# Will this change to a Trainium2 kernel pass its check?

The kernel runs 4 model parts in a row (deberta, fastc, griffin, zamba) on the 8 cores of one Trainium2 chip. It is written with Tile and Bass and kept as a source tree under src/, which a build step joins into one file. The check builds it, runs it in the instruction-level simulator with the race detector on, and compares the outputs with a reference. The source before the change passes.

## The change

~~~diff
--- a/src/common/norms.py
+++ b/src/common/norms.py
@@ -5,15 +5,11 @@
 WARM_BANK, WARM = 3, 9
 def spans(first, last):
     return [Span("ln_stats", 24 * 3, first, last, copies=2), Span("ln_mv", 8, first, last, copies=2), Span("ln_rstd", 4, first, last, copies=2)]
-def rstd_of(k, var, n, eps, scale=1.0, on_act=True):
-    nc, r = k.nc, k.sb("ln_rstd", [128, 1], F32)
-    if on_act:
-        nc.scalar.activation(out=r[:n], in_=var, func=ROOT, bias=k[f"eps{eps}"][:n], scale=scale)
-    else:
-        nc.vector.tensor_scalar(out=r[:n], in0=var, scalar1=scale, scalar2=eps, op0=ALU.mult, op1=ALU.add)
-        nc.gpsimd.tensor_tensor(out=r[:n], in0=r[:n], in1=k["neghalf"][:n], op=ALU.pow)
+def rstd_of(k, var, n, eps, scale=1.0):
+    r = k.sb("ln_rstd", [128, 1], F32)
+    k.nc.scalar.activation(out=r[:n], in_=var, func=ROOT, bias=k[f"eps{eps}"][:n], scale=scale)
     return r[:n]
-def layer_stats(k, x, eps, parts=(), add=None, dummies=WARM, jobs=0, on_act=True):
+def layer_stats(k, x, eps, parts=(), add=None, dummies=WARM, jobs=0):
     k.idle(jobs, True)
     warm.keep(k, WARM_BANK, dummies)
     n, width = x.shape
@@ -25,7 +21,7 @@
         for at in range(lo, hi, CHUNK):
             k.nc.vector.bn_stats(out=st[:n, at // CHUNK, :], in_=x[:, at : at + CHUNK])
     k.nc.vector.bn_aggr(out=mv[:n], in_=st[:n].rearrange("p a b -> p (a b)"))
-    return mv[:n, 0:1], rstd_of(k, mv[:n, 1:2], n, eps, on_act=on_act)
+    return mv[:n, 0:1], rstd_of(k, mv[:n, 1:2], n, eps)
 def normalize(k, out, x, mean, rstd):
     k.nc.vector.tensor_scalar(out=out, in0=x, scalar1=mean, scalar2=rstd, op0=ALU.subtract, op1=ALU.mult)
 def affine(k, out, between, x, mean, rstd, gain, bias):
--- a/src/deberta/attention.py
+++ b/src/deberta/attention.py
@@ -33,6 +33,5 @@
     k.stream.advance("d.out", k["d_mixr1"][0:1, 0, 0:16])
     for name in GAINS:
         vectors.spread(k, "d_" + name, k["d_" + name], D, (2, 3))
-        warm.keep(k, 1, 4)
-    warm.keep(k, 1, 4)
+        warm.keep(k, 1, 2)
 
--- a/src/fastc/attention.py
+++ b/src/fastc/attention.py
@@ -1,5 +1,5 @@
 from src.common import softmax, warm
-from src.common.kit import AF, ALU, BF, F32
+from src.common.kit import AF, ALU, BF, F32, ROOT
 from src.fastc import qkv
 from src.fastc.config import EDGE, OWN, RUN, WIN
 HALF = 384
@@ -36,6 +36,10 @@
     softmax.Section(k, [unit(i) for i in range(6)], jobs, banks).run("f_attention", PLAN, tiles)
     k.window.post("mix", out[:, 1:9].rearrange("p s t -> p (s t)"), rearrange="R (a b) (S t) -> S (R b) a t", sizes={"b": RUN})
     k.stream.advance("f.out", k["f_mixr"][0:1, 0, 0:16])
-    k.table(AF.Sigmoid)
-    warm.keep(k, 3, 14)
+    nc.gpsimd.tensor_copy(out=k.sb("tick", [1, 16])[:], in_=k["f_mixr"][0:1, 0, 0:16])
+    k.window.deliver(k["y0"][:])
+    for name in ("g_yu", "g_ri"):
+        k.stream.start_aside(name)
+    k.table(ROOT)
+    warm.keep(k, 3, 9)
 
--- a/src/fastc/conv.py
+++ b/src/fastc/conv.py
@@ -1,14 +1,13 @@
 from src.common import norms
 from src.common.arena import Banks
-from src.common.kit import AF, ALU, F32
+from src.common.kit import AF, ALU, F32, ROOT
 from src.common.matmul import accumulate, narrow, pieces, wide
 from src.fastc.config import D, EDGE, EPS, KD, OWN, TAPS, WIN
 def gated(k):
     nc, cols, w = k.nc, k["f_cols_"], k.stream.get("f_pw1")
     n, hT = k.sb("f_n", [WIN, D]), k.sb("f_hT", [128, KD, WIN])
-    mean, rstd = norms.layer_stats(k, k["f_x2"][:], EPS, dummies=12, on_act=False)
-    k.window.deliver(k["y0"][:])
-    k.stream.start_aside("g_yu")
+    mean, rstd = norms.layer_stats(k, k["f_x2"][:], EPS, dummies=12)
+    k.table(AF.Sigmoid)
     norms.normalize(k, n[:], k["f_x2"][:], mean, rstd)
     norms.turn_affine(k, Banks(k, [4, 5]), n[:], hT, lambda f: cols.at("g_c", f), lambda f: cols.at("b_c", f), order=k["f_perm"][:])
     sig, uT = k.sb("f_sig", [128, KD, WIN], F32), k.sb("f_uT", [128, KD, WIN])
@@ -29,11 +28,13 @@
 def run(k):
     nc, cols = k.nc, k["f_cols_"]
     uT = gated(k)
+    k.table(ROOT)
     ps = k.ps(0, [128, D], F32)
     for f in range(KD):
         accumulate(nc, ps[:OWN, f * 128 : (f + 1) * 128], [(uT[:, f, j : j + OWN], k["f_diag"][:, j, f, :]) for j in range(TAPS)])
     n, sT = k.sb("f_n", [OWN, D]), k.sb("f_sT", [128, KD, OWN])
-    mean, rstd = norms.layer_stats(k, ps[:OWN], EPS, on_act=False)
+    mean, rstd = norms.layer_stats(k, ps[:OWN], EPS)
+    k.table(AF.Silu)
     banks = Banks(k, [4, 5])
     for lo in range(0, KD, 2):
         def silu(_, turned, lo=lo):
@@ -43,6 +44,7 @@
         part = slice(lo * 128, (lo + 2) * 128)
         norms.normalize(k, n[:, part], ps[:OWN, part], mean, rstd)
         norms.turn(k, banks, n[:, part], 2, silu)
+    k.table(ROOT)
     w = k.stream.get("f_pw2")
     parts = pieces(k, (1,), OWN, D)
     narrow(k, parts, lambda f: sT[:, f, :], lambda f: w[:, f, :], KD, (k["f_bpw2"],))
--- a/src/fastc/ffn.py
+++ b/src/fastc/ffn.py
@@ -4,10 +4,10 @@
 from src.common.matmul import pieces
 from src.common.mlp import CHUNK, Block, feed_forward
 from src.fastc.config import D, EPS, KD, KF, OWN
-def block(k, i, x, row, out, between, meanwhile, jobs=0, dummies=0, on_act=True):
+def block(k, i, x, row, out, between, meanwhile, jobs=0, dummies=0):
     nc, cols = k.nc, k["f_cols_"]
     n, hT, hid = k.sb("f_n", [OWN, D]), k.sb("f_hT", [128, KD, OWN]), k.sb(f"f_hid{i}", [128, KF, OWN])
-    mean, rstd = norms.layer_stats(k, x, EPS, dummies=dummies, jobs=jobs, on_act=on_act)
+    mean, rstd = norms.layer_stats(k, x, EPS, dummies=dummies, jobs=jobs)
     norms.normalize(k, n[:], x, mean, rstd)
     norms.turn_affine(k, Banks(k, [4, 5]), n[:], hT, lambda f: cols.at(f"g_f{i}", f), lambda f: cols.at(f"b_f{i}", f))
     k.table(AF.Silu)
@@ -21,5 +21,5 @@
 def first(k, between, meanwhile):
     block(k, 1, k["y0"][:, :D], k["f_bf1"], k.sb("f_x1", [128, D], F32)[:OWN], between, meanwhile, dummies=7)
 def second(k, between):
-    block(k, 2, k["f_x3"][:], k["f_bf2"], k.sb("f_x4", [OWN, D], F32)[:], between, lambda: k.stream.start_aside("g_ri"), jobs=4, on_act=False)
+    block(k, 2, k["f_x3"][:], k["f_bf2"], k.sb("f_x4", [OWN, D], F32)[:], between, lambda: None, jobs=1, dummies=6)
 
--- a/src/fastc/qkv.py
+++ b/src/fastc/qkv.py
@@ -6,7 +6,7 @@
 from src.common.stream import Bundle
 from src.fastc.config import D, EDGE, EPS, HD, KD, OWN, RUN, TOKENS, WIN
 HALF = TOKENS // 2
-WAIT = 40
+WAIT = 24
 def expect(k, root):
     k.t["f_edges"] = every = [k.nc.dram_tensor(f"f_edges{i}", [8 * EDGE, D], F32)[:, :] for i in range(2)]
     k.open(root, hall=k.sb("f_hall", [128, KD // 2, 2 * TOKENS])[:], first=every[0], last=every[1], mix=k.sb("f_mixr", [128, HD // RUN, WIN])[:])
--- a/src/fastc/tail.py
+++ b/src/fastc/tail.py
@@ -3,7 +3,7 @@
 from src.fastc.config import D, EPS, OWN
 def run(k):
     x4 = k["f_x4"]
-    mean, rstd = norms.layer_stats(k, x4[:], EPS, dummies=2, jobs=5)
+    mean, rstd = norms.layer_stats(k, x4[:], EPS, dummies=4, jobs=2)
     n, y1 = k.sb("f_n5", [OWN, D], F32), k.sb("y1", [OWN, D])
     norms.affine(k, y1[:], n[:], x4[:], mean, rstd, k["f_gout"][:], k["f_bout"][:])
 
--- a/src/griffin/mlp.py
+++ b/src/griffin/mlp.py
@@ -21,7 +21,7 @@
         k.nc.scalar.activation(out=gl[:], in_=t[:], func=AF.Gelu_apprx_tanh)
     def unit(self, m):
         self.k.nc.vector.tensor_tensor(out=self.hid[:, m, :], in0=self.ps[m, 1][:], in1=self.gl[m][:], op=ALU.mult)
-    def gated(self, first, second=lambda: None):
+    def gated(self, first=lambda: None, second=lambda: None, third=lambda: None):
         self.product(0, 1)
         self.gate(0)
         self.product(1, 0)
@@ -31,9 +31,10 @@
         self.gate(1)
         self.product(2, 0)
         self.unit(1)
+        second()
         self.product(2, 1)
+        third()
         self.gate(2)
-        second()
         self.unit(2)
     def down(self):
         k, w, hid, part = self.k, self.k.stream.get("g_down"), self.hid, self.k.sb("g_part", [128, KD, HALF])
--- a/src/griffin/plan.py
+++ b/src/griffin/plan.py
@@ -53,6 +53,6 @@
         Load("g_yu", [128, KD, 2 * CH], lambda: channels("w_y", "w_u"), "f.out", "f.ffn2", aside=True),
         whole("g_gate", [128, KD, HID], tiles("w_mgate"), "f.out", "g.end"), whole("g_up", [128, KD, HID], tiles("w_mup"), "f.out", "g.end"),
         whole("g_down", [128, MH, D], tiles("w_mdown"), "f.out", "z.in"), whole("g_wo", [128, KR, 128], tiles("w_o"), "f.out", "g.mlp"),
-        Load("g_ri", [128, KR, 2 * CH], lambda: channels("w_r", "w_i"), "f.conv", "g.gate", aside=True),
+        Load("g_ri", [128, KR, 2 * CH], lambda: channels("w_r", "w_i"), "f.out", "g.gate", aside=True),
     ]
 
--- a/src/griffin/recurrent.py
+++ b/src/griffin/recurrent.py
@@ -45,6 +45,6 @@
         ts = k.sb("g_ts", [128, HALF])
         dve.tensor_tensor(out=ts[:n], in0=trail[i][:n], in1=sides[i][:n], op=ALU.mult)
         sends.append(lambda post=post, ts=ts: post(k, "t", half, ts))
-    k.t["g_trails"], k.t["g_made"] = trail, [keep[0][:], keep[1][:EXT], thi[0][:], trail[0][:], trail[1][:EXT]]
+    k.t["g_trails"], k.t["g_made"] = trail, [keep[0][:], keep[1][:EXT], thi[0][:], trail[0][:]]
     return sends
 
--- a/src/schedule.py
+++ b/src/schedule.py
@@ -81,12 +81,12 @@
     g_inproj.gather(k)
     g_inproj.prepare(k)
     z_inputs.build_rest(k)
-    k.idle(12, True)
+    k.idle(8, True)
     g_inproj.residual(k)
     parts = [g_inproj.project(k, half) for half in range(2)]
     k.window.deliver(k["y1"][:])
     export.store(k, 1, k["y1_root"])
-    k.idle(4)
+    k.idle(3)
     g_channels.expect(k, **z_inproj.destinations(k))
     k.table(AF.Exp)
     sums = [g_recurrent.gates(k, half, banks) for half, banks in enumerate(((0, 1, 2), (3, 6, 7)))]
@@ -99,7 +99,7 @@
     g_output.send_squares(k, 0, g_output.project(k, 0))
     for send in sends[1]:
         send()
-    warm.keep(k, 4, 16)
+    k.idle(7)
     k.t["g_hiddens"] = hiddens = [g_mlp.Hidden(k, half, banks) for banks in [Banks(k, [0, 1, 2, 3])] for half in range(2)]
     hiddens[0].product(0, 0)
     hiddens[0].norm()
@@ -112,13 +112,16 @@
 def zamba(k):
     y2, y3 = [export.columns(k, 2, 2, 128, half) for half in range(2)], [export.tile(k, "y3_all", 256) for _ in range(2)]
     last = k["g_hiddens"][1]
+    squares = []
+    def block():
+        g_mlp.finish(k, 0)
+        squares.append(z_inproj.gather(k))
     last.product(0, 0)
-    last.gated(lambda: None)
+    last.gated(second=block, third=lambda: z_inproj.send_squares(k, squares[0]))
     k.table(ROOT)
     z_inproj.prepare(k)
-    g_mlp.finish(k, 0)
-    z_inproj.gather(k)
     last.down()
+    k.idle(len(k.jobs))
     def behind(i):
         if i == 0:
             z_ssd.split_run(k)
--- a/src/zamba/inproj.py
+++ b/src/zamba/inproj.py
@@ -9,7 +9,9 @@
 def gather(k):
     own = k["y2T"][:, :TOKENS]
     k.window.post("z_h", own, repeat="R p t -> S p R t")
-    k.window.post("z_ss", rms.add_squares(k, "z", 7, rms.squares(k, "z", own, True))[:], repeat="R p t -> S (R p) t")
+    return rms.squares(k, "z", own, True)
+def send_squares(k, sq):
+    k.window.post("z_ss", rms.add_squares(k, "z", 7, sq)[:], repeat="R p t -> S (R p) t")
 def residual(k):
     k.nc.gpsimd.tensor_copy(out=k.sb("z_x", [128, 2, TOKENS])[:], in_=k["z_h"][:, ds((k.rank("gpsimd") % 4) * 2, 2), :])
 def product(k, bank, at, n):
--- a/src/zamba/plan.py
+++ b/src/zamba/plan.py
@@ -8,7 +8,7 @@
 def spans():
     s = Span
     out = [
-        s("z_h", KB * ROW, "g.proj", "z.ssd"), s("z_ss8", 2 * ROW, "g.proj", "z.proj"), s("z_x", 2 * ROW, "z.proj", "z.out"), s("z_wf", KB * COLS * 2, "f.ffn2", "z.ssd"), s("z_gains", 2 * KB * 256, "f.qkv", "g.out"),
+        s("z_h", KB * ROW, "g.proj", "z.ssd"), s("z_ss8", 2 * ROW, "g.proj", "z.proj"), s("z_x", 2 * ROW, "z.proj", "z.out"), s("z_wf", KB * COLS * 2, "f.ffn2", "z.ssd"), s("z_gains", 2 * KB * 256, "f.qkv", "z.in"),
         s("z_diag", TAPS * TILES * 256, "g.in", "z.conv"), s("z_mask", 256, "d.end", "z.ssd"), s("z_sel", HEADS * 256, "d.end", "z.ssd"), s("z_run3", ROW, "d.end", "z.ssd"), s("z_dskip", HEADS * 256, "g.in", "z.ssd"), s("z_one", 4 * TOKENS, "d.end", "z.ssd"),
         s("z_negA", 4, "f.qkv", "z.ssd"), s("z_skip", 4 * HEADS, "g.in"), s("z_dtw", 2 * KB * HEADS * 2, "d.mlp", "z.in"), s("z_skip16", 2 * HEADS, "d.out", "g.in"),
         s("z_gz", 2 * HEADS * ROW, "z.conv", "z.ssd"), s("z_gzo", 2 * HEADS * ROW, "z.conv", "z.ssd"), s("z_t", 2 * ROW, "z.conv", copies=3), s("z_th", 2 * ROW, "z.conv", copies=3), s("z_ct", 2 * ROW, "z.proj", "z.conv", copies=3), s("z_rest", 2 * ROW, "z.proj", "z.conv"), s("z_mid", ROW, "z.proj", "z.conv"), s("z_u", TILES * (TOKENS + PAD + 1) * 2, "z.in", "z.conv"),
@@ -34,7 +34,7 @@
     pg = [((every, every, slice(i * STATE, (i + 1) * STATE)), u[:, :, ds(group + INNER + 2 * i * STATE, STATE)]) for i in range(2)]
     out = [
         Load("z_v", [128, 2 * KB, CH], [((every,) * 3, u[:, :, ds(k.rank("sync") * CH, CH)])], "f.qkv", "g.in"),
-        Load("z_z", [128, 2 * KB, CH], [((every,) * 3, z)], "f.out", "g.out"),
+        Load("z_z", [128, 2 * KB, CH], [((every,) * 3, z)], "f.out", "z.in"),
         Load("z_pg", [128, 2 * KB, 2 * STATE], pg, "f.qkv", "g.in"),
     ]
     return out + [Load("z_wo", [128, HEADS, D], [((every,) * 3, tiles("w_o"))], "z.proj", "z.out")]
~~~

## Review

The diff moves start_aside for g_yu and g_ri, and window.deliver of y0, from src/fastc/conv.py and src/fastc/ffn.py to the end of src/fastc/attention.py, and it drops trail[1] from g_made. Where are these names, z_gains, z_z and the tick tile defined and used across src/?

~~~text
$ grep -rnE 'start_aside|g_made|\.deliver\(|"tick"|z_gains|z_z"|g_ri"|g_yu"|neghalf|def idle|def table|on_act|f\.out"|g_trails' src
src/griffin/inputs.py:31:    for job in jobs(k, wf, lambda: k.stream.get("g_yu"), "g_gains", KB):
src/griffin/recurrent.py:7:    w, every, out = k.stream.get("g_ri"), k[f"g_u{half}"], []
src/griffin/recurrent.py:42:        start = k["g_trails"][i][:n, HALF - 1 :] if half else 0.0
src/griffin/recurrent.py:48:    k.t["g_trails"], k.t["g_made"] = trail, [keep[0][:], keep[1][:EXT], thi[0][:], trail[0][:], trail[1][:EXT]]
src/griffin/plan.py:53:        Load("g_yu", [128, KD, 2 * CH], lambda: channels("w_y", "w_u"), "f.out", "f.ffn2", aside=True),
src/griffin/plan.py:54:        whole("g_gate", [128, KD, HID], tiles("w_mgate"), "f.out", "g.end"), whole("g_up", [128, KD, HID], tiles("w_mup"), "f.out", "g.end"),
src/griffin/plan.py:55:        whole("g_down", [128, MH, D], tiles("w_mdown"), "f.out", "z.in"), whole("g_wo", [128, KR, 128], tiles("w_o"), "f.out", "g.mlp"),
src/griffin/plan.py:56:        Load("g_ri", [128, KR, 2 * CH], lambda: channels("w_r", "w_i"), "f.conv", "g.gate", aside=True),
src/deberta/plan.py:19:        Span("d_y2", D * 4, "d.end", "f.ffn1"), Span("d_n2", D * 4, "d.end", "f.ffn1"), Span("y0", D * 2, "d.end", "f.out"),
src/deberta/qkv.py:13:def take_keys(k, i, lo, ps, on_act):
src/deberta/qkv.py:16:    if on_act:
src/schedule.py:87:    k.window.deliver(k["y1"][:])
src/schedule.py:98:    warm.follow(k, 3, k["g_made"])
src/schedule.py:130:            k.window.deliver(g_mlp.rows(k, 0)[:])
src/schedule.py:147:    k.window.deliver(g_mlp.rows(k, 1)[:], 1)
src/schedule.py:154:        k.window.deliver(z_output.finish(k, t)[:], 2 + t)
src/common/kit.py:24:    def table(self, func):
src/common/kit.py:25:        self.nc.scalar.activation(out=self.sb("spare", [128, 1], F32)[:], in_=self["neghalf"][:], func=func, scale=-1.0)
src/common/kit.py:28:    def idle(self, count, act_only=False):
src/common/stream.py:34:            tick = self.kit.sb("tick", [1, 16], after.dtype)
src/common/stream.py:42:    def start_aside(self, name):
src/common/consts.py:6:    return [Span("ident", 256, first, last), Span("ident32", 512, first, last), Span("ones", 256, first, last), Span("neghalf", 4, first, last), Span("spare", 4, first, last), Span("ones8", 512, first, last), Span("ones32", 512, first, last), Span("tick", 64, first, last, copies=2), Span("pick", 
src/common/consts.py:19:    nc.gpsimd.memset(k.sb("neghalf", [128, 1], F32)[:], -0.5)
src/common/softmax.py:15:    def __init__(self, q, key, bias, pT, qt, on_act, needs=(), after=None):
src/common/softmax.py:16:        self.q, self.key, self.bias, self.pT, self.qt, self.on_act, self.needs, self.after = q, key, bias, pT, qt, on_act, needs, after
src/common/softmax.py:103:        u, engine = self.units[i], "act" if self.units[i].on_act else "dve"
src/common/softmax.py:108:        inst = self.nc.scalar.copy(out=dst, in_=self.tr[i % 2][:]) if u.on_act else self.nc.vector.tensor_copy(out=dst, in_=self.tr[i % 2][:])
src/common/norms.py:8:def rstd_of(k, var, n, eps, scale=1.0, on_act=True):
src/common/norms.py:10:    if on_act:
src/common/norms.py:14:        nc.gpsimd.tensor_tensor(out=r[:n], in0=r[:n], in1=k["neghalf"][:n], op=ALU.pow)
src/common/norms.py:16:def layer_stats(k, x, eps, parts=(), add=None, dummies=WARM, jobs=0, on_act=True):
src/common/norms.py:28:    return mv[:n, 0:1], rstd_of(k, mv[:n, 1:2], n, eps, on_act=on_act)
src/fastc/config.py:7:STAGES = ["f.ffn1", "f.qkv", "f.attn", "f.out", "f.conv", "f.ffn2", "f.end"]
src/fastc/plan.py:13:        s("f_x1", D * 4, "f.ffn1", "f.out"),
src/fastc/plan.py:19:        s("f_va", 6 * HD * 2, "f.qkv", "f.attn"), s("f_mix", 10 * WIN * 2, "f.attn", "f.out"), s("f_mixr", HD // RUN * WIN * 2, "f.ffn1", "f.out"),
src/fastc/plan.py:20:        s("f_x2", D * 4, "f.out", "f.ffn2"), s("f_sig", KD * WIN * 4, "f.conv"), s("f_uT", KD * WIN * 2, "f.conv"),
src/fastc/plan.py:55:        Load("f_qkv", [128, KD, c], pieces, "d.mlp", "f.attn"), Load("f_wo", [128, HD // RUN, D], wo, "d.mlp", "f.out", whole=True),
src/fastc/conv.py:9:    mean, rstd = norms.layer_stats(k, k["f_x2"][:], EPS, dummies=12, on_act=False)
src/fastc/conv.py:10:    k.window.deliver(k["y0"][:])
src/fastc/conv.py:11:    k.stream.start_aside("g_yu")
(55 lines in all)
~~~

The grep placed most names: the y0 span lasts from d.end to f.out, f_mixr from f.ffn1 to f.out, tick is a two-copy span, and stream.py:34 and 42 hold the tick tile and start_aside; 15 lines, including some for z_gains and z_z, were cut. From those lines: on which queue does start_aside run, and how does advance use tick?

~~~text
$ cat -n src/common/stream.py | sed -n '1,80p'
1	from src.common.arena import Span
2	from src.common.kit import BF
3	SEMAPHORES = 8
4	PIECE_BYTES = 2048
5	DMA_DONE = 16
6	class Load:
7	    def __init__(self, name, shape, pieces, when, until, urgent=False, whole=False, aside=False):
8	        self.aside = aside
9	        self.name, self.shape, self.when, self.until, self.urgent, self.nbytes = name, shape, when, until, urgent, 2
10	        for d in shape[1:]:
11	            self.nbytes *= d
12	        self.given = pieces if callable(pieces) else lambda: pieces
13	        self.whole = whole
14	    @property
15	    def pieces(self):
16	        return self.given() if self.whole else [p for piece in self.given() for p in split(*piece)]
17	    def span(self):
18	        return Span("w_" + self.name, self.nbytes, self.when, self.until)
19	def split(where, src):
20	    tiles = src.shape[1]
21	    step = max(1, PIECE_BYTES // (2 * src.shape[2]))
22	    first = where[1].start or 0
23	    for lo in range(0, tiles, step):
24	        hi = min(tiles, lo + step)
25	        yield (where[0], slice(first + lo, first + hi), *where[2:]), src[:, lo:hi, :]
26	class Stream:
27	    def __init__(self, kit, loads, stages):
28	        self.kit, self.tiles, self.turn = kit, {}, 0
29	        self.loads = sorted((load for load in loads if not load.aside), key=lambda load: (stages.index(load.when), not load.urgent))
30	        self.aside = {load.name: load for load in loads if load.aside}
31	        self.sems = [kit.tc.alloc_semaphore(f"ring{i}") for i in range(SEMAPHORES)]
32	    def advance(self, stage, after=None, count=99, queue=None):
33	        if after is not None:
34	            tick = self.kit.sb("tick", [1, 16], after.dtype)
35	            self.kit.nc.sync.dma_start(out=tick[:, : after.shape[-1]], in_=after)
36	        while self.loads and self.loads[0].when == stage and count:
37	            self.start(self.loads.pop(0), queue or self.kit.nc.sync)
38	            count -= 1
39	    def ring(self):
40	        self.turn += 1
41	        return self.sems[self.turn % SEMAPHORES]
42	    def start_aside(self, name):
43	        self.start(self.aside[name], self.kit.nc.gpsimd, self.kit.tc.alloc_semaphore("aside_" + name))
44	    def start(self, load, queue, sem=None):
45	        k, sem = self.kit, sem or self.ring()
46	        tile, pieces = k.sb("w_" + load.name, load.shape, BF), load.pieces
47	        self.tiles[load.name] = tile
48	        with k.tc.tile_critical(name="load_" + load.name, done={(sem, DMA_DONE * len(pieces)): [tile]}):
49	            for where, src in pieces:
50	                queue.dma_start(out=tile[where], in_=src).then_inc(sem, DMA_DONE)
51	    def get(self, name):
52	        return self.tiles[name]
53	class Bundle:
54	    def __init__(self, kit, name, queue=None):
55	        self.kit, self.name, self.queue, self.moves = kit, name, queue or kit.nc.sync, []
56	    def dma_start(self, *, out, in_):
57	        self.moves.append((out, in_))
58	    def start(self, *sources):
59	        tc = self.kit.tc
60	        sem = tc.alloc_semaphore(self.name) if self.queue is self.kit.nc.gpsimd else self.kit.stream.ring()
61	        tiles = [self.kit.owner[n] for n in dict.fromkeys(out.tensor.name for out, _ in self.moves)]
62	        with tc.tile_critical(name=self.name, done={(sem, DMA_DONE * len(self.moves)): [*tiles, *sources]}):
63	            for out, in_ in self.moves:
64	                self.queue.dma_start(out=out, in_=in_).then_inc(sem, DMA_DONE)
~~~

stream.py:42-50 showed start_aside issuing a named load on gpsimd with its own semaphore, and advance at lines 33-35 copying into tick on the sync queue. k.idle, called in the diff, is in src/common/kit.py per the grep, and k.sb, called at stream.py:46, likely is too. How does kit.sb place a tile, and what do table and idle run?

~~~text
$ cat -n src/common/kit.py | sed -n '1,75p'
1	from concourse import bass, mybir
2	from src.common.exchange import Window
3	BF, F32 = mybir.dt.bfloat16, mybir.dt.float32
4	AF, ALU = mybir.ActivationFunctionType, mybir.AluOpType
5	ROOT = AF.Abs_reciprocal_sqrt
6	ds = bass.ds
7	class Kit:
8	    def __init__(self, tc, ins, outs):
9	        self.tc, self.nc, self.outs = tc, tc.nc, outs
10	        self.ins = {n: h[tuple(slice(None) for _ in h.shape)] for n, h in ins.items()}
11	        self.t, self.owner = {}, {}
12	        self.ranks, self.jobs = {}, []
13	        self.arena = self.stream = self.window = self.counts = None
14	    def rank(self, engine):
15	        if engine not in self.ranks:
16	            self.ranks[engine] = getattr(self.nc, engine).partition_id()
17	        return self.ranks[engine]
18	    def sb(self, name, shape, dtype=BF):
19	        tile = self.arena.sb(name, shape, dtype)
20	        self.t[name] = self.owner[tile[:].tensor.name] = tile
21	        return tile
22	    def ps(self, bank, shape, dtype=F32):
23	        return self.arena.ps(bank, shape, dtype)
24	    def table(self, func):
25	        self.nc.scalar.activation(out=self.sb("spare", [128, 1], F32)[:], in_=self["neghalf"][:], func=func, scale=-1.0)
26	    def later(self, *jobs):
27	        self.jobs += jobs
28	    def idle(self, count, act_only=False):
29	        for _ in range(min(count, len(self.jobs))):
30	            self.jobs.pop(0)(act_only)
31	    def open(self, *roots, **dsts):
32	        if self.window:
33	            self.window.close()
34	        self.window = Window(self, dsts, roots)
35	    def __getitem__(self, name):
36	        return self.t[name]
~~~

kit.py:28-30 showed idle popping jobs from one list in order with an act_only flag, so the changed counts in the diff shift jobs to later places; kit.py:18-21 hands placement to an arena. Where does each idle stand, and where do g_made and the zamba part lie?

~~~text
$ cat -n src/schedule.py | sed -n '48,127p'
48	def build_zamba(k):
49	    k["z_cols_"].build(k, 6)
50	    z_inputs.build(k)
51	def deberta(k):
52	    d_inputs.turn_x(k)
53	    d_qkv.first(k)
54	    d_attention.run(k)
55	    k.rank("scalar")
56	    k.table(ROOT)
57	    f_inputs.patterns(k)
58	    f_inputs.spread_tables(k)
59	    z_inputs.load_steps(k)
60	    load_later_inputs(k)
61	    d_output.run(k)
62	    return d_mlp.run(k, lambda: f_inputs.build(k), lambda: f_inputs.turn(k))
63	def fastc(k, rest):
64	    y0 = export.rows(k, 0, 96, 768)
65	    f_qkv.expect(k, y0)
66	    def behind_norm():
67	        rest()
68	        z_inputs.patterns(k)
69	    f_ffn.first(k, lambda: build_griffin(k), behind_norm)
70	    f_qkv.run(k, lambda: build_zamba(k))
71	    f_attention.run(k)
72	    f_output.run(k)
73	    f_conv.run(k)
74	    export.store(k, 0, y0)
75	    z_inputs.fold_weights(k)
76	    k.t["y1_root"] = y1 = export.rows(k, 1, 96, 512)
77	    g_inproj.expect(k, y1)
78	    f_ffn.second(k, lambda: (g_inputs.fold_weights(k), k.table(ROOT)))
79	    f_tail.run(k)
80	def griffin(k):
81	    g_inproj.gather(k)
82	    g_inproj.prepare(k)
83	    z_inputs.build_rest(k)
84	    k.idle(12, True)
85	    g_inproj.residual(k)
86	    parts = [g_inproj.project(k, half) for half in range(2)]
87	    k.window.deliver(k["y1"][:])
88	    export.store(k, 1, k["y1_root"])
89	    k.idle(4)
90	    g_channels.expect(k, **z_inproj.destinations(k))
91	    k.table(AF.Exp)
92	    sums = [g_recurrent.gates(k, half, banks) for half, banks in enumerate(((0, 1, 2), (3, 6, 7)))]
93	    sends = [g_recurrent.scan(k, half, sums[half], *parts[half]) for half in range(1)]
94	    for send in sends[0]:
95	        send()
96	    sends.append(g_recurrent.scan(k, 1, sums[1], *parts[1]))
97	    k.table(ROOT)
98	    warm.follow(k, 3, k["g_made"])
99	    g_output.send_squares(k, 0, g_output.project(k, 0))
100	    for send in sends[1]:
101	        send()
102	    warm.keep(k, 4, 16)
103	    k.t["g_hiddens"] = hiddens = [g_mlp.Hidden(k, half, banks) for banks in [Banks(k, [0, 1, 2, 3])] for half in range(2)]
104	    hiddens[0].product(0, 0)
105	    hiddens[0].norm()
106	    squares = []
107	    hiddens[0].gated(lambda: squares.append(g_output.project(k, 1)))
108	    g_output.send_squares(k, 1, squares[0])
109	    k.table(ROOT)
110	    hiddens[0].down()
111	    hiddens[1].norm()
112	def zamba(k):
113	    y2, y3 = [export.columns(k, 2, 2, 128, half) for half in range(2)], [export.tile(k, "y3_all", 256) for _ in range(2)]
114	    last = k["g_hiddens"][1]
115	    last.product(0, 0)
116	    last.gated(lambda: None)
117	    k.table(ROOT)
118	    z_inproj.prepare(k)
119	    g_mlp.finish(k, 0)
120	    z_inproj.gather(k)
121	    last.down()
122	    def behind(i):
123	        if i == 0:
124	            z_ssd.split_run(k)
125	            z_inproj.residual(k)
126	            k.stream.advance("z.proj", k["z_h"][0:1, 0, 0:16])
127	        if i == 3:
~~~

schedule.py:75-102 showed the idles at lines 84 and 89 in griffin, fold_weights of zamba at 75 and of griffin at 78, and the warm.keep at 102 that becomes an idle. Hazards: late jobs against spans, y0 delivered earlier, g_ri and z_z sharing bytes, gather ahead of prepare, a freed g_made tile. Which tiles do z_inputs' jobs touch?

~~~text
$ cat -n src/zamba/inputs.py | sed -n '1,70p'
1	from src.common.fold import gains, jobs, narrow_job
2	from src.common.kit import AF, ALU, F32
3	from src.common.taps import diagonals
4	from src.common.stream import Bundle
5	from src.zamba.config import CH, COLS, HEADS, KB, STATE, TAPS, TILES, TOKENS
6	from src.zamba.plan import columns
7	from src.zamba.ssd import ROWS
8	FAR = -1.0e30
9	def load(k):
10	    k.t["z_cols_"] = cols = columns(k, "gpsimd")
11	    small = Bundle(k, "z_small", k.nc.gpsimd)
12	    cols.load(k, small)
13	    small.dma_start(out=k.sb("z_skip16", [128, HEADS])[:], in_=k.ins["zamba_skip"].partition_broadcast(128))
14	    small.start()
15	def load_steps(k):
16	    tiny = Bundle(k, "z_tiny", k.nc.gpsimd)
17	    tiny.dma_start(out=k.sb("z_dtw", [128, 2 * KB, HEADS])[:], in_=k.ins["zamba_w_dt"].rearrange("(k p) n -> p k n", p=128))
18	    tiny.start()
19	def patterns(k):
20	    nc = k.nc
21	    mask = k.sb("z_mask", [128, 128])
22	    nc.gpsimd.memset(mask[:], 0.0)
23	    nc.gpsimd.affine_select(out=mask[:], in_=mask[:], pattern=[[1, 128]], compare_op=ALU.is_ge, fill=FAR, base=0, channel_multiplier=-1)
24	    sel = k.sb("z_sel", [ROWS, HEADS, 128])
25	    nc.gpsimd.memset(sel[:], 0.0)
26	    for q in range(0, ROWS, 32):
27	        nc.gpsimd.tensor_copy(out=sel[q : q + HEADS], in_=k["ident"][:HEADS, :HEADS].unsqueeze(2).broadcast_to([HEADS, HEADS, 128]))
28	    nc.gpsimd.memset(k.sb("z_run3", [ROWS, TOKENS])[:], 0.0)
29	    nc.gpsimd.memset(k.sb("z_one", [HEADS, TOKENS], F32)[:], 1.0)
30	def build(k):
31	    cols = k["z_cols_"]
32	    gains(k, "z_gains", 2 * KB, lambda i: cols.at("g_a", i))
33	    neg = k.sb("z_negA", [HEADS, 1], F32)
34	    k.nc.scalar.activation(out=neg[:], in_=cols.at("a_log"), func=AF.Exp)
35	    k.nc.vector.tensor_scalar(out=neg[:], in0=neg[:], scalar1=-1.0, scalar2=None, op0=ALU.mult)
36	def build_rest(k):
37	    nc, cols = k.nc, k["z_cols_"]
38	    nc.vector.tensor_copy(out=k.sb("z_skip", [128, HEADS], F32)[:], in_=k["z_skip16"][:])
39	    diagonals(k, k.sb("z_dskip", [128, HEADS, 128])[:], 128, lambda h: k["z_skip"][:, h : h + 1])
40	    diag = k.sb("z_diag", [128, TILES, TAPS, 128])
41	    for i in range(TILES):
42	        diagonals(k, diag[:, i], 128, lambda j: cols.at(f"taps{i}", j), 0.5)
43	def fold_weights(k):
44	    wf = k.sb("z_wf", [128, KB, COLS])
45	    def part(at, n):
46	        return wf[:, :, at : at + n]
47	    k.later(*jobs(k, part(CH, CH), lambda: k.stream.get("z_v"), "z_gains", KB))
48	    k.later(*jobs(k, part(2 * CH, 2 * STATE), lambda: k.stream.get("z_pg"), "z_gains", KB))
49	    k.later(narrow_job(k, part(2 * CH + 2 * STATE, HEADS), lambda: k["z_dtw"], "z_gains", KB))
50	    k.later(*jobs(k, part(0, CH), lambda: k.stream.get("z_z"), "z_gains", KB))
~~~

inputs.py:43-50 showed four job groups in order z_v, z_pg, z_dtw, z_z, each reading z_gains, all from src/common/fold.py. The diff lowers the idle counts, so the number of jobs per group decides which run late. What jobs does fold.py make, how large is KB, and where do stages turn?

~~~text
$ grep -rnE '^def (jobs|narrow_job|gains)|yield|return \[|return lambda|^[A-Z, ]*(KB|CH|STAGES|STEP|COLS|STATE|HEADS|TILES)[A-Z, ]* = |\.idle\(|jobs=|k\.later|\.enter\(|\.stage\(|arena\.[a-z]+\(|for (lo|at|i|f) in' src
src/griffin/config.py:4:CH, MAIN, EXT, PART = 160, 128, 32, 16
src/griffin/config.py:5:KB, KR, KD = BLOCK // 128, WIDTH // 128, D // 128
src/griffin/config.py:10:STAGES = ["g.in", "g.proj", "g.gate", "g.scan", "g.out", "g.mlp", "g.down", "g.end"]
src/griffin/inproj.py:43:        accumulate(nc, ps[:n], [(wf[:, f, at : at + n], norms.pair_part(h, f, first, HALF)) for f in range(KB)])
src/griffin/mlp.py:14:        accumulate(k.nc, ps[:], [(w[:, f, m * 128 : (m + 1) * 128], k[f"g_hall{self.half}"][:, f, :]) for f in range(KD)])
src/griffin/mlp.py:40:        products = [Product([(w[:, m, f * 128 : (f + 1) * 128], hid[:, m, :]) for m in range(MH)], part[:, f, :]) for f in range(KD)]
src/griffin/plan.py:52:    return [
src/deberta/config.py:1:TOKENS, D, FF, HEADS, HD = 768, 768, 3072, 12, 64
src/deberta/config.py:10:STAGES = ["d.in", "d.qkv", "d.attn", "d.out", "d.mlp", "d.end"]
src/deberta/inputs.py:23:    first, second, third = (Bundle(k, f"d_small{i}", nc.scalar if i == 0 else nc.sync) for i in range(3))
src/deberta/inputs.py:41:        for f in range(KD):
src/deberta/inputs.py:49:    for f in range(KD):
src/deberta/mlp.py:12:    block = Block("d_up", up, [k.stream.get(f"d_up{i}") for i in range(3)], lambda m: k.stream.get(f"d_down{m // 8}")[:, m % 8, :], KD, KF, AF.Gelu_apprx_tanh, k["d_bups"], (k["d_ba"], k["d_bdown"]))
src/deberta/mlp.py:21:    return lambda: columns(NEXT, D)
src/deberta/plan.py:16:        *(Span(f"d_mixr{i}", 8 * OWN * 2, "d.attn", "d.out") for i in range(2)), *(Span(f"d_mixo{i}", 4 * OWN * 2, "d.out") for i in range(2)),
src/deberta/plan.py:39:    out += [Load(f"d_up{i}", [128, KD, 1024], [((every, every, every), up[:, :, i * 1024 : (i + 1) * 1024])], "d.in", "d.mlp") for i in range(FF // 1024)]
src/deberta/plan.py:40:    return out + [Load(f"d_down{i}", [128, 8, D], [((every, every, every), down[:, i * 8 : (i + 1) * 8, :])], "d.out", "d.mlp") for i in range(KF // 8)]
src/deberta/qkv.py:9:    return [(w[:, f, WID + at : WID + at + n], k["d_xT"][:, f, lo : lo + Q]) for f in range(KD)]
src/deberta/qkv.py:12:    return [(w[:, f, at : at + n], k["d_xq"][:, f, :]) for f in range(KD)]
src/deberta/qkv.py:24:    for i in range(2):
src/deberta/qkv.py:26:    for lo in (0, Q):
src/deberta/qkv.py:39:            return [(ps[b][:, j * WID : (j + 1) * WID], [(k["d_xT"][:, f, (t + j) * 128 : (t + j + 1) * 128], w[:, f, 2 * WID : 3 * WID]) for f in range(KD)]) for j in range(2)]
src/deberta/qkv.py:43:    return jobs | {f"V{i}": values((i + 1) % 2, 2 * i) for i in range(3)}
src/schedule.py:37:STAGES = D_STAGES + F_STAGES + G_STAGES + Z_STAGES
src/schedule.py:84:    k.idle(12, True)
src/schedule.py:89:    k.idle(4)
src/common/warm.py:5:    return [Span("zeros", 2 * N, first, last)]
src/common/kit.py:19:        tile = self.arena.sb(name, shape, dtype)
src/common/kit.py:23:        return self.arena.ps(bank, shape, dtype)
src/common/arena.py:30:    use = [sum(size(item) for item in named.items() if any(a <= i <= b for a, b in item[1][2])) // 1024 for i in range(len(stages))]
src/common/stream.py:23:    for lo in range(0, tiles, step):
src/common/stream.py:25:        yield (where[0], slice(first + lo, first + hi), *where[2:]), src[:, lo:hi, :]
src/common/stream.py:31:        self.sems = [kit.tc.alloc_semaphore(f"ring{i}") for i in range(SEMAPHORES)]
src/common/mlp.py:5:CHUNK = 512
src/common/mlp.py:6:TILES = CHUNK // 128
src/common/mlp.py:9:    return [Span("mlp_act", 2 * CHUNK, first, last, copies=ACTS)]
src/common/mlp.py:15:    first(k, b, hT, hid, [k.ps(i, [128, CHUNK], F32) for i in wide], [k.ps(i, [128, TILES, hT.shape[2]], BF) for i in turned])
src/common/mlp.py:38:                for i in range(TILES):
src/common/counts.py:21:        self.sets = [{e: kit.tc.alloc_semaphore(f"{e}{i}") for e in ENGINES} for i in range(SETS)]
src/common/rms.py:4:    return [Span(f"{prefix}_sq", 2 * n * wide, first, last, copies=2), Span(f"{prefix}_ss", 4 * n, first, last, copies=sums),
(102 lines in all)
~~~

That grep was cut at 40 of its 102 lines and did not show the job bodies or KB for zamba; it showed stages enumerated in schedule.py:37, used by src/common/arena.py:30. The first line of src/zamba/inputs.py names src/common/fold.py. How many jobs does each group have, and what does act_only change in the engine that a job uses?

~~~text
$ cat -n src/common/fold.py | sed -n '1,60p'
1	from src.common.kit import BF, F32
2	from src.common.taps import diagonals
3	BANKS = (4, 5)
4	def gains(k, name, n, col):
5	    diag = k.sb(name, [128, n, 128], BF)
6	    diagonals(k, diag[:], 128, col)
7	def jobs(k, out, raw, diag, n_k):
8	    def one(kt, act_only=False):
9	        w, n = raw(), out.shape[2]
10	        ps = k.ps(BANKS[kt % 2], [128, 512], F32)
11	        for i, part in enumerate((kt, n_k + kt)):
12	            k.nc.tensor.matmul(ps[:, :n], lhsT=k[diag][:, part, :], rhs=w[:, part, :], start=i == 0, stop=i == 1)
13	        if kt % 2 or act_only:
14	            k.nc.scalar.copy(out=out[:, kt, :], in_=ps[:, :n])
15	        else:
16	            k.nc.vector.tensor_copy(out=out[:, kt, :], in_=ps[:, :n])
17	    return [lambda act_only=False, kt=kt: one(kt, act_only) for kt in range(n_k)]
18	def narrow_job(k, out, raw, diag, n_k):
19	    def all_tiles(act_only=False):
20	        w, n = raw(), out.shape[2]
21	        ps = k.ps(BANKS[0], [128, n_k, n], F32)
22	        for kt in range(n_k):
23	            for i, part in enumerate((kt, n_k + kt)):
24	                k.nc.tensor.matmul(ps[:, kt, :], lhsT=k[diag][:, part, :], rhs=w[:, part, :], start=i == 0, stop=i == 1)
25	        if act_only:
26	            k.nc.scalar.copy(out=out, in_=ps[:])
27	        else:
28	            k.nc.vector.tensor_copy(out=out, in_=ps[:])
29	    return all_tiles
~~~

fold.py:7-29 showed one job per k-tile and a single narrow job, reading the raw tile and the diagonal only when popped. With fewer pops before schedule.py:89, the z_pg jobs at inputs.py:48 may run after their g.in span. The grep pointed to src/griffin/inproj.py:43: does g_inproj pop jobs too, and what tiles does it allocate?

~~~text
$ cat -n src/griffin/inproj.py | sed -n '1,60p'
1	from src.common import norms
2	from src.common.arena import Banks
3	from src.common.kit import AF, ALU, F32, ds
4	from src.common.matmul import accumulate
5	from src.common.taps import convolve
6	from src.griffin import channels
7	from src.griffin.config import BLOCK, EPS, EXT, HALF, KB, MAIN, OWN, PAD, TOKENS
8	def expect(k, root):
9	    k.open(root, h=k.sb("g_h", [128, KB // 2, 2 * 768])[:], rs=k.sb("g_rs", [1, 768], F32)[:], **channels.channel_tiles(k, "u"))
10	def gather(k):
11	    nc, y1 = k.nc, k["y1"]
12	    y1T, sq, ss = k.sb("g_y1T", [128, KB // 2, OWN, 2]), k.sb("g_ysq", [OWN, BLOCK]), k.sb("ln_mv", [128, 2], F32)
13	    def evac(lo, ps):
14	        nc.vector.tensor_copy(out=y1T[:].rearrange("p k t j -> p k j t"), in_=ps[:].rearrange("p (k j) t -> p k j t", j=2))
15	    norms.turn(k, Banks(k, [6]), y1[:], KB, evac)
16	    k.window.post("h", y1T[:].rearrange("p k t j -> p k (t j)"), repeat="R p k f -> S p k (R f)")
17	    nc.scalar.activation(out=sq[:], in_=y1[:], func=AF.Square, accum_out=ss[:OWN, 0:1])
18	    rstd = norms.rstd_of(k, ss[:OWN, 0:1], OWN, EPS, 1.0 / BLOCK)
19	    ps, row = k.ps(7, [128, OWN], F32), k.sb("g_row", [1, OWN], F32)
20	    nc.tensor.matmul(ps[:1], lhsT=rstd, rhs=k["ident32"][:OWN, :OWN], start=True, stop=True)
21	    nc.vector.tensor_copy(out=row[:], in_=ps[:1])
22	    k.window.post("rs", row[:], repeat="R p t -> S p (R t)")
23	def spread(k, half):
24	    ps, rb = k.ps(6 + half, [128, HALF], F32), k.sb("g_rin", [128, HALF], F32)
25	    k.nc.tensor.matmul(ps[:], lhsT=k["ones32"][:1], rhs=k["g_rs"][:, half * HALF : (half + 1) * HALF], start=True, stop=True)
26	    k.nc.scalar.copy(out=rb[:], in_=ps[:])
27	    return rb[:]
28	def prepare(k):
29	    k.t["g_us"] = [k.sb("g_u", [128, TOKENS + PAD]) for _ in range(2)]
30	    cols = k["g_cols_"]
31	    for t, n, bias in ((k["g_us"][0], MAIN, cols.at("b_u")), (k["g_us"][1], EXT, cols.at("yu_e", part=slice(EXT, 2 * EXT)))):
32	        k.nc.vector.tensor_scalar(out=t[:n, :PAD], in0=bias.broadcast_to([n, PAD]), scalar1=-1.0, scalar2=None, op0=ALU.mult)
33	def residual(k):
34	    f = k.rank("gpsimd") % 4
35	    own = k["g_h"][:].rearrange("p k (t j) -> p k t j", j=2)[:, ds(f // 2, 1), :TOKENS, ds(f % 2, 1)]
36	    k.nc.gpsimd.tensor_copy(out=k.sb("g_x", [128, TOKENS])[:], in_=own)
37	def project(k, half):
38	    nc, cols, wf, h, u, cb = k.nc, k["g_cols_"], k["g_wf"], k["g_h"], k["g_us"], k["g_cb"]
39	    banks, first = Banks(k, [0, 1, 2, 3]), half * HALF
40	    rb = spread(k, half)
41	    def product(at, n):
42	        ps = banks.take([128, HALF], F32)
43	        accumulate(nc, ps[:n], [(wf[:, f, at : at + n], norms.pair_part(h, f, first, HALF)) for f in range(KB)])
44	        return ps
45	    here = slice(PAD + first, PAD + first + HALF)
46	    side, uc = ([k.sb(name, [128, HALF]) for _ in range(2)] for name in ("g_side", "g_uc"))
47	    pu = product(MAIN, MAIN)
48	    nc.vector.tensor_tensor(out=u[0][:, here], in0=pu[:], in1=rb, op=ALU.mult)
49	    pe = product(2 * MAIN, 2 * EXT)
50	    nc.vector.tensor_tensor(out=u[1][:EXT, here], in0=pe[EXT : 2 * EXT], in1=rb[EXT : 2 * EXT], op=ALU.mult)
51	    conv = Banks(k, [4, 5])
52	    for i, (diag, n, post) in enumerate((("g_diag", MAIN, channels.post_main), ("g_diag_e", EXT, channels.post_extra))):
53	        ps = conv.take([128, HALF], F32)
54	        convolve(k, ps[:n], k[diag][:], u[i][:n, first : first + HALF + PAD], HALF)
55	        nc.vector.tensor_scalar(out=uc[i][:n], in0=ps[:n], scalar1=cb[:n, i : i + 1], scalar2=None, op0=ALU.add)
56	        post(k, "u", half, uc[i])
57	    py = product(0, MAIN)
58	    for i, (ps, n, bias) in enumerate(((py, MAIN, cols.at("b_y")), (pe, EXT, cols.at("yu_e", part=slice(0, EXT))))):
59	        t = k.sb("g_ty", [128, HALF], F32)
60	        nc.vector.tensor_tensor(out=t[:n], in0=ps[:n], in1=rb[:n], op=ALU.mult)
~~~

inproj.py:1-60 showed no idle; its remaining lines and other poppers are unlisted so far. z_pg is declared to g.in, and schedule.py:89 with three pops likely leaves z_pg jobs unrun. The grep pointed to src/common/arena.py:30: how does the arena place spans over stages, and what happens to a tile whose bytes a later tile takes?

~~~text
$ cat -n src/common/arena.py | sed -n '1,80p'
1	import random
2	from concourse import bass
3	SBUF_BYTES = 192 * 1024
4	BANK_BYTES = 2048
5	BANKS = 8
6	ALIGN = 32
7	TRIES = 400
8	class Span:
9	    def __init__(self, name, nbytes, first, last=None, copies=1):
10	        self.name, self.first, self.last, self.copies = name, first, last or first, copies
11	        self.nbytes = -(-nbytes // ALIGN) * ALIGN
12	def lay_out(spans, stages):
13	    at = {s: i for i, s in enumerate(stages)}
14	    named = {}
15	    for s in spans:
16	        one = named.setdefault(s.name, (s.nbytes, s.copies, []))
17	        assert one[:2] == (s.nbytes, s.copies) and at[s.first] <= at[s.last], s.name
18	        one[2].append((at[s.first], at[s.last]))
19	    def size(item):
20	        return item[1][0] * item[1][1]
21	    def life(item):
22	        return sum(b - a + 1 for a, b in item[1][2])
23	    seed = random.Random(1)
24	    for _ in range(TRIES):
25	        by_size, by_life, noise = seed.uniform(0.5, 2.5), seed.uniform(0, 3), seed.uniform(0, 1)
26	        order = sorted(named.items(), key=lambda x: -(size(x) ** by_size) * life(x) ** by_life * seed.uniform(1 - noise / 2, 1 + noise))
27	        plan, peak = place(order)
28	        if peak <= SBUF_BYTES:
29	            return plan
30	    use = [sum(size(item) for item in named.items() if any(a <= i <= b for a, b in item[1][2])) // 1024 for i in range(len(stages))]
31	    raise AssertionError(f"no plan fits: KB used by stage are {dict(zip(stages, use))}")
32	def place(items):
33	    placed, plan = [], {}
34	    for name, (nbytes, copies, lives) in items:
35	        size = nbytes * copies
36	        busy = sorted((o, o + n) for o, n, other in placed if any(x <= b and a <= y for a, b in lives for x, y in other))
37	        off = 0
38	        for lo, hi in busy:
39	            if off + size <= lo:
40	                break
41	            off = max(off, hi)
42	        placed.append((off, size, lives))
43	        plan[name] = (off, nbytes, copies)
44	    return plan, max(o + n for o, n, _ in placed)
45	class Arena:
46	    def __init__(self, tc, stack, spans, stages):
47	        self.plan = lay_out(spans, stages)
48	        self.turn = {}
49	        self.sbuf = stack.enter_context(tc.tile_pool(name="arena", bufs=1))
50	        self.psum = stack.enter_context(tc.tile_pool(name="banks", bufs=1, space=bass.MemoryType.PSUM))
51	    def sb(self, name, shape, dtype):
52	        off, nbytes, copies = self.plan[name]
53	        i = self.turn.get(name, 0)
54	        self.turn[name] = i + 1
55	        return self.sbuf.tile(shape, dtype, name=f"{name}_{i}", tag=f"{name}_{i}", offset=off + nbytes * (i % copies))
56	    def ps(self, bank, shape, dtype):
57	        i = self.turn["bank"] = self.turn.get("bank", 0) + 1
58	        return self.psum.tile(shape, dtype, name=f"ps{i}", tag=f"ps{i}", offset=bank * BANK_BYTES)
59	class Banks:
60	    def __init__(self, kit, banks, width=1):
61	        self.kit, self.banks, self.width, self.i = kit, banks, width, 0
62	    def take(self, shape, dtype):
63	        bank = self.banks[self.i % len(self.banks)]
64	        self.i += 1
65	        return self.kit.ps(bank, shape, dtype)
~~~

arena.py:32-44 showed that only spans whose stages do not meet can share bytes, and arena.py:51-55 showed no check of stage at use; what a late access does lies in the library. The cut grep listed the pops at schedule.py:84 and 89, but perhaps not every pop place. Which lines of src/ pop or queue jobs, and what is zamba's KB?

~~~text
$ grep -rnE '\.idle\(|jobs=[a-z0-9]|\.later\(|\.jobs\b|^D, .*=|^[A-Z, ]*\bKB\b[A-Z, ]* =|"w_" \+|"z_pg"' src
src/griffin/config.py:5:KB, KR, KD = BLOCK // 128, WIDTH // 128, D // 128
src/schedule.py:84:    k.idle(12, True)
src/schedule.py:89:    k.idle(4)
src/common/kit.py:12:        self.ranks, self.jobs = {}, []
src/common/kit.py:27:        self.jobs += jobs
src/common/kit.py:29:        for _ in range(min(count, len(self.jobs))):
src/common/kit.py:30:            self.jobs.pop(0)(act_only)
src/common/stream.py:18:        return Span("w_" + self.name, self.nbytes, self.when, self.until)
src/common/stream.py:46:        tile, pieces = k.sb("w_" + load.name, load.shape, BF), load.pieces
src/common/softmax.py:23:        self.k, self.nc, self.units, self.jobs, self.counts = k, k.nc, units, jobs, k.counts.take()
src/common/softmax.py:36:                if token in self.jobs:
src/common/softmax.py:37:                    self.multiply(token, self.jobs[token])
src/common/softmax.py:38:                elif token.upper() in self.jobs and token != token.upper():
src/common/softmax.py:39:                    self.take_out(token, self.jobs[token.upper()])
src/common/norms.py:16:def layer_stats(k, x, eps, parts=(), add=None, dummies=WARM, jobs=0, on_act=True):
src/common/norms.py:17:    k.idle(jobs, True)
src/fastc/tail.py:6:    mean, rstd = norms.layer_stats(k, x4[:], EPS, dummies=2, jobs=5)
src/fastc/ffn.py:7:def block(k, i, x, row, out, between, meanwhile, jobs=0, dummies=0, on_act=True):
src/fastc/ffn.py:10:    mean, rstd = norms.layer_stats(k, x, EPS, dummies=dummies, jobs=jobs, on_act=on_act)
src/fastc/ffn.py:24:    block(k, 2, k["f_x3"][:], k["f_bf2"], k.sb("f_x4", [OWN, D], F32)[:], between, lambda: k.stream.start_aside("g_ri"), jobs=4, on_act=False)
src/zamba/config.py:4:KB = BLOCK // 128
src/zamba/inputs.py:47:    k.later(*jobs(k, part(CH, CH), lambda: k.stream.get("z_v"), "z_gains", KB))
src/zamba/inputs.py:48:    k.later(*jobs(k, part(2 * CH, 2 * STATE), lambda: k.stream.get("z_pg"), "z_gains", KB))
src/zamba/inputs.py:49:    k.later(narrow_job(k, part(2 * CH + 2 * STATE, HEADS), lambda: k["z_dtw"], "z_gains", KB))
src/zamba/inputs.py:50:    k.later(*jobs(k, part(0, CH), lambda: k.stream.get("z_z"), "z_gains", KB))
src/zamba/plan.py:38:        Load("z_pg", [128, 2 * KB, 2 * STATE], pg, "f.qkv", "g.in"),
~~~

The complete list: jobs pop at schedule.py:84 and 89 and through norms.py:17 from ffn.py:24 and tail.py:6; zamba's KB is BLOCK // 128, BLOCK unprinted; g.proj spans were not shown. The griffin stages are in src/griffin/config.py, and src/griffin/plan.py:53-56 uses them. Which tiles begin at g.proj or later, after z_pg's g.in end?

~~~text
$ cat -n src/griffin/plan.py | sed -n '1,58p'
1	from src.common import rms
2	from src.common.arena import Span
3	from src.common.columns import Columns, row, rows_of
4	from src.common.kit import ds
5	from src.common.stream import Load
6	from src.griffin.config import CH, D, HALF, HID, KB, KD, KR, MAIN, MH, OWN, PAD, PART, TAPS, TOKENS
7	ROW = TOKENS * 2
8	HROW = HALF * 2
9	def spans():
10	    s = Span
11	    out = [
12	        s("g_y1T", KB * OWN * 2, "g.in"), s("g_ysq", 512 * 2, "g.in"), s("g_row", OWN * 4, "g.in"), s("g_rs", 768 * 4, "f.ffn2", "g.proj"), s("g_rin", 2 * HROW, "g.proj", copies=2), s("g_ty", 2 * HROW, "g.proj", copies=2),
13	        s("g_h", KB * 768 * 2, "f.ffn2", "g.proj"), s("g_x", ROW, "g.proj", "g.mlp"), s("g_cb", 8, "f.ffn1", "g.proj"), s("g_bt", 4, "f.ffn1"),
14	        s("g_wf", KB * 2 * CH * 2, "f.ffn2", "g.proj"), s("g_gains", 2 * KB * 256, "f.ffn1", "f.ffn2"), s("g_diag", TAPS * 256, "f.ffn1", "g.proj"), s("g_diag_e", TAPS * 64, "f.ffn1", "g.proj"),
15	        s("g_hc", 8, "f.ffn1", "g.scan"), s("g_hb", 16, "f.ffn1", "g.scan"),
16	        s("g_side", HROW, "g.proj", "g.scan", copies=4), s("g_u", (TOKENS + PAD) * 2, "g.in", "g.proj", copies=2), s("g_uc", HROW, "g.proj", "g.scan", copies=4),
17	        s("g_uall", KR * HROW, "f.ffn2", "g.gate", copies=2), s("g_ts", HROW, "g.scan", "g.mlp", copies=4), s("g_tall", KR * HROW, "g.proj", "g.mlp", copies=2),
18	        s("g_x1", 2 * ROW, "g.out", "z.out"), s("g_x1g", HROW, "g.out", "g.mlp", copies=2), s("g_hall", KD * HROW, "g.proj", "g.end", copies=2),
19	        s("g_ss8", 2 * HROW, "g.proj", "g.end", copies=2), s("g_got", KD * HROW, "g.proj", "z.ssd", copies=2),
20	        s("g_t", 2 * HROW, "g.mlp", "g.end", copies=2), s("g_gl", 2 * HROW, "g.mlp", "g.end", copies=2),
21	        s("g_hid", MH * HROW, "g.mlp", "z.in", copies=2), s("g_part", KD * HROW, "g.down", "z.in", copies=2), s("g_y", 2 * HROW, "g.end", "z.ssd", copies=2), s("y2T", ROW, "g.end", "z.out"), s("g_rows", HROW, "z.proj", "z.out", copies=2),
22	    ]
23	    out += [s("g_" + n, 2 * HROW, "g.gate", "g.scan", copies=2) for n in ("thr", "thi", "keep", "q", "iu")] + [s("g_trail", 2 * HROW, "g.gate", "g.scan", copies=4)]
24	    out += Columns.spans("g_cols", 26, "d.out", "f.ffn1", "g.end")
25	    return out + rms.spans("g", HALF, "g.out", "z.ssd", 2)
26	def runs(k, engine):
27	    r = k.rank(engine)
28	    return (r * MAIN, MAIN), (r * PART + 8 * MAIN, PART), (r * PART + 9 * MAIN, PART)
29	def columns(k, engine):
30	    main, *extra = runs(k, engine)
31	    def v(name, run=None):
32	        ap = k.ins["griffin_" + name]
33	        return ap if run is None else ap[ds(*run)]
34	    def taps(run):
35	        return v("taps")[:, ds(*run)]
36	    entries = [("g_a", rows_of(v("g_a"))), ("taps", [(0, taps(main))]), ("taps_e", [(i * PART, taps(e)) for i, e in enumerate(extra)])]
37	    entries += [(n, row(v(n, main))) for n in ("b_y", "b_u", "b_r", "b_i", "rate")] + [(n, row(v(n))) for n in ("b_o", "g_m")]
38	    entries += [(n + m + "_e", row(*(v("b_" + x, e) for x in (n, m) for e in extra))) for n, m in ("yu", "ri")]
39	    return Columns("g_cols", entries + [("rate_e", row(*(v("rate", e) for e in extra)))])
40	def loads(k):
41	    every = slice(None)
42	    def tiles(name):
43	        return k.ins["griffin_" + name].rearrange("(k p) n -> p k n", p=128)
44	    def whole(name, shape, src, when, until):
45	        return Load(name, shape, [((every,) * 3, src)], when, until)
46	    def channels(first, second):
47	        (main, *extra), out, at = runs(k, "gpsimd"), [], 0
48	        for name, run in ((first, main), (second, main), *((n, e) for n in (first, second) for e in extra)):
49	            out.append(((every, every, slice(at, at + run[1])), tiles(name)[:, :, ds(*run)]))
50	            at += run[1]
51	        return out
52	    return [
53	        Load("g_yu", [128, KD, 2 * CH], lambda: channels("w_y", "w_u"), "f.out", "f.ffn2", aside=True),
54	        whole("g_gate", [128, KD, HID], tiles("w_mgate"), "f.out", "g.end"), whole("g_up", [128, KD, HID], tiles("w_mup"), "f.out", "g.end"),
55	        whole("g_down", [128, MH, D], tiles("w_mdown"), "f.out", "z.in"), whole("g_wo", [128, KR, 128], tiles("w_o"), "f.out", "g.mlp"),
56	        Load("g_ri", [128, KR, 2 * CH], lambda: channels("w_r", "w_i"), "f.conv", "g.gate", aside=True),
57	    ]
~~~

plan.py:12-20 showed g_rin, g_ty, g_x, g_side, g_uc, g_hall, g_got and others beginning at g.proj, one stage after z_pg ends, while inproj.py:24 and 46 allocate before schedule.py:89. The arena's tile call with offset (arena.py:55) decides the outcome: does the library's text say how a later access to a displaced tile is treated, as a wait, a cycle or an error?

~~~text
$ grep -rnE '(overlap|displac|releas|evict).*(tile|slot|read|wait|access)|(tile|slot).*(overlap|releas|deadlock|cycle)|[Dd]eadlock' docs
(library or docs, not printed)
~~~

The docs grep answered: docs/trainium-docs/programming-models/02-tile.md:48 makes a hand-placed tile's first write wait for the last use of the tiles that were written before it on its bytes, and line 246 makes a release depend on every accessor. Pops before project fall from 21 to 11, below the 16 that z_v and z_pg likely need.

## Verdict

1. The change pops 1, 2, 8, 3 and 7 fold jobs, then the rest; before it was 4, 5, 12 and 4.
2. inputs.py:47-50 queues KB jobs on z_v, KB on z_pg, one on z_dtw and KB on z_z. The z_h slice (rank % 4) * 2, width 2, needs KB of at least 8, so z_pg ends at job 16 or later.
3. Before, 4+5+12 = 21 jobs ran ahead of project. Now 1+2+8 = 11 do; idle(3) reaches 14 and the rest of z_pg runs in idle(7), after gates and scans.
4. z_pg still ends at g.in (zamba/plan.py:38), though z_gains and z_z were extended to z.in. arena.py:32-44 may give its bytes to g_rin, g_side, g_uc, g_hall or g_got (griffin/plan.py:12-19), from g.proj on.
5. The first write of such a tile waits for every z_pg reader. The late matmuls of fold.py:12 likely stand behind project's or gates' matmuls on the tensor engine, which need that write: a cycle. This risk weighs most; the actual offsets were not computed, so the overlap is likely, not proved.
6. Open: early y0 delivery and start_aside, g_ri's longer span and the total memory fit, gather before z_inproj.prepare, and the trail[1] removal. Each is weighed lower.

Forecast: deadlock.

## The check

~~~text
tile_stack_deberta_fastc_griffin_zamba.py: 50 modules, 2082 lines
E   concourse.bass_interp.DeadlockException: Deadlock detected!
E   Tile g_side_0_3022 (needed by I-3061, InstActivation from src/griffin/inproj.py:61) is waiting for a slot of tag 'g_side_0' (without tag= or offset=, a tile's tag is its name) of pool 'arena' (bufs=1); live tiles on the bytes of that tag's free slots: w_z_pg_0_1622.
E   If tiles on the same bytes must be live at the same time, give one of them other bytes, for example with offset= or a larger ring window.
Core 0 deadlocked waiting for tile slot g_side_0_3022 (space=SB, bytes=65536, tag=Some("g_side_0_arena_97")) in I-3061
(cores stuck: [0]; every core's waits and its program are in check.log)
1 failed
~~~

## Finding the cause

The check named g_side_0 waiting for the bytes of w_z_pg_0 at inproj.py:61, the predicted cycle. z_pg's last job now runs in the idle that replaced schedule.py:102, so its span needs a later end. Which stages do the tiles allocated around that idle declare: which spans begin at g.out, g.mlp or later, and what are the values of zamba's constants?

~~~text
$ grep -rnE '"(g\.out|g\.mlp|g\.down|g\.scan|g\.gate)"|^(BLOCK|[A-Z, ]*(STATE|CH|HEADS|TOKENS|D|PAD)[A-Z, ]*) = |k\.idle' src
src/griffin/config.py:1:TOKENS, D, BLOCK, WIDTH, FF = 512, 1024, 512, 1280, 3072
src/griffin/config.py:4:CH, MAIN, EXT, PART = 160, 128, 32, 16
src/griffin/config.py:5:KB, KR, KD = BLOCK // 128, WIDTH // 128, D // 128
src/griffin/config.py:6:HID = FF // 8
src/griffin/config.py:8:TAPS, PAD = 4, 3
src/griffin/config.py:10:STAGES = ["g.in", "g.proj", "g.gate", "g.scan", "g.out", "g.mlp", "g.down", "g.end"]
src/griffin/plan.py:13:        s("g_h", KB * 768 * 2, "f.ffn2", "g.proj"), s("g_x", ROW, "g.proj", "g.mlp"), s("g_cb", 8, "f.ffn1", "g.proj"), s("g_bt", 4, "f.ffn1"),
src/griffin/plan.py:15:        s("g_hc", 8, "f.ffn1", "g.scan"), s("g_hb", 16, "f.ffn1", "g.scan"),
src/griffin/plan.py:16:        s("g_side", HROW, "g.proj", "g.scan", copies=4), s("g_u", (TOKENS + PAD) * 2, "g.in", "g.proj", copies=2), s("g_uc", HROW, "g.proj", "g.scan", copies=4),
src/griffin/plan.py:17:        s("g_uall", KR * HROW, "f.ffn2", "g.gate", copies=2), s("g_ts", HROW, "g.scan", "g.mlp", copies=4), s("g_tall", KR * HROW, "g.proj", "g.mlp", copies=2),
src/griffin/plan.py:18:        s("g_x1", 2 * ROW, "g.out", "z.out"), s("g_x1g", HROW, "g.out", "g.mlp", copies=2), s("g_hall", KD * HROW, "g.proj", "g.end", copies=2),
src/griffin/plan.py:20:        s("g_t", 2 * HROW, "g.mlp", "g.end", copies=2), s("g_gl", 2 * HROW, "g.mlp", "g.end", copies=2),
src/griffin/plan.py:21:        s("g_hid", MH * HROW, "g.mlp", "z.in", copies=2), s("g_part", KD * HROW, "g.down", "z.in", copies=2), s("g_y", 2 * HROW, "g.end", "z.ssd", copies=2), s("y2T", ROW, "g.end", "z.out"), s("g_rows", HROW, "z.proj", "z.out", copies=2),
src/griffin/plan.py:23:    out += [s("g_" + n, 2 * HROW, "g.gate", "g.scan", copies=2) for n in ("thr", "thi", "keep", "q", "iu")] + [s("g_trail", 2 * HROW, "g.gate", "g.scan", copies=4)]
src/griffin/plan.py:25:    return out + rms.spans("g", HALF, "g.out", "z.ssd", 2)
src/griffin/plan.py:55:        whole("g_down", [128, MH, D], tiles("w_mdown"), "f.out", "z.in"), whole("g_wo", [128, KR, 128], tiles("w_o"), "f.out", "g.mlp"),
src/griffin/plan.py:56:        Load("g_ri", [128, KR, 2 * CH], lambda: channels("w_r", "w_i"), "f.out", "g.gate", aside=True),
src/deberta/config.py:1:TOKENS, D, FF, HEADS, HD = 768, 768, 3072, 12, 64
src/deberta/config.py:4:WID = HPC * HD
src/deberta/config.py:6:KD, KF = D // 128, FF // 128
src/deberta/plan.py:8:BAND = TOKENS + Q - 128
src/schedule.py:84:    k.idle(8, True)
src/schedule.py:89:    k.idle(3)
src/schedule.py:102:    k.idle(7)
src/schedule.py:124:    k.idle(len(k.jobs))
src/common/mlp.py:5:CHUNK = 512
src/common/norms.py:4:CHUNK = 256
src/common/norms.py:13:    k.idle(jobs, True)
src/build.py:155:LOADED = {}
src/fastc/config.py:1:TOKENS, D, FF, HEADS, HD = 768, 512, 2048, 8, 64
src/fastc/config.py:2:OWN, EDGE, TAPS = 96, 4, 9
src/fastc/config.py:5:KD, KF = D // 128, FF // 128
src/zamba/config.py:1:TOKENS, D, BLOCK, INNER, STATE = 256, 2048, 1024, 4096, 128
src/zamba/config.py:2:HEADS, HD = 4, 128
src/zamba/config.py:3:CH = HEADS * HD
src/zamba/config.py:8:TAPS, PAD = 4, 3
~~~

The same output left open which instruction holds z_pg at the deadlock. The check names I-3061 as the waiting activation and points to check.log for each core's waits. Which lines of check.log mention the z_pg tile, the g_side tile or fold.py?

~~~text
$ grep -rnE 'z_pg|g_side_0|fold\.py|I-3061' check.log
3:Core 0, ins I-3064, InstActivation from src/griffin/inproj.py:61 deadlocked waiting for instruction I-3061, InstActivation from src/griffin/inproj.py:61 to start in instruction I-3064
111:Core 0, ins I-3691, InstMatmult from src/common/fold.py:12 deadlocked waiting for instruction I-3105, InstMatmult from src/common/matmul.py:7 to start in instruction I-3691
112:Core 0, ins I-3691, InstMatmult from src/common/fold.py:12 deadlocked waiting for instruction I-3094, InstMatmult from src/common/taps.py:8 to start in instruction I-3691
113:Core 0, ins I-3692, InstMatmult from src/common/fold.py:12 deadlocked waiting for instruction I-3691, InstMatmult from src/common/fold.py:12 to start in instruction I-3692
114:Core 0, ins I-3693, InstTensorCopy from src/common/fold.py:14 deadlocked waiting for instruction I-3692, InstMatmult from src/common/fold.py:12 to complete in instruction I-3693
115:Core 0, ins I-3693, InstTensorCopy from src/common/fold.py:14 deadlocked waiting for instruction I-3111, InstActivation from src/griffin/inproj.py:61 to start in instruction I-3693
116:Core 0, ins I-3695, InstMatmult from src/common/fold.py:12 deadlocked waiting for instruction I-3692, InstMatmult from src/common/fold.py:12 to start in instruction I-3695
117:Core 0, ins I-3695, InstMatmult from src/common/fold.py:12 deadlocked waiting for instruction I-3086, InstMatmult from src/common/taps.py:8 to start in instruction I-3695
118:Core 0, ins I-3696, InstMatmult from src/common/fold.py:12 deadlocked waiting for instruction I-3695, InstMatmult from src/common/fold.py:12 to start in instruction I-3696
119:Core 0, ins I-3697, InstTensorCopy from src/common/fold.py:16 deadlocked waiting for instruction I-3696, InstMatmult from src/common/fold.py:12 to complete in instruction I-3697
120:Core 0, ins I-3697, InstTensorCopy from src/common/fold.py:16 deadlocked waiting for instruction I-3110, InstTensorTensor from src/griffin/inproj.py:60 to start in instruction I-3697
121:Core 0, ins I-3699, InstMatmult from src/common/fold.py:12 deadlocked waiting for instruction I-3691, InstMatmult from src/common/fold.py:12 to start in instruction I-3699
122:Core 0, ins I-3699, InstMatmult from src/common/fold.py:12 deadlocked waiting for instruction I-3696, InstMatmult from src/common/fold.py:12 to start in instruction I-3699
123:Core 0, ins I-3700, InstMatmult from src/common/fold.py:12 deadlocked waiting for instruction I-3699, InstMatmult from src/common/fold.py:12 to start in instruction I-3700
124:Core 0, ins I-3701, InstTensorCopy from src/common/fold.py:14 deadlocked waiting for instruction I-3700, InstMatmult from src/common/fold.py:12 to complete in instruction I-3701
125:Core 0, ins I-3701, InstTensorCopy from src/common/fold.py:14 deadlocked waiting for instruction I-3693, InstTensorCopy from src/common/fold.py:14 to start in instruction I-3701
[cut]
~~~

The grep of src/ showed no span of zamba/plan.py beginning at g.mlp, and g_t, g_gl and g_hid beginning there; check.log:111-125 put fold matmuls behind taps.py and matmul.py instructions. BLOCK 1024 gives KB 8. With z_pg's span ended at g.out, does the build order everything, and does the run pass?

The message names g_side_0, first written by I-3061 at inproj.py:61, waiting for the bytes of w_z_pg_0. KB is 1024 // 128 = 8, so z_pg's jobs are 9 to 16 in the list of inputs.py:47-50. The change pops 1 + 2 + 8 = 11 before project; before it 4 + 5 + 12 = 21 did. Jobs 12 to 14 now run at schedule.py:89 and jobs 15 and 16 at schedule.py:102, while zamba/plan.py:38 still ends z_pg at g.in, so the arena gave its bytes to g_side of g.proj. The late matmul, I-3691 in check.log:111, waits behind project's instructions, so z_pg cannot be released. Line 84's drop from 12 to 8, with the lower jobs counts in ffn.py and tail.py, set it off.

~~~diff
--- a/src/zamba/plan.py
+++ b/src/zamba/plan.py
@@ -35,7 +35,7 @@
     out = [
         Load("z_v", [128, 2 * KB, CH], [((every,) * 3, u[:, :, ds(k.rank("sync") * CH, CH)])], "f.qkv", "g.in"),
         Load("z_z", [128, 2 * KB, CH], [((every,) * 3, z)], "f.out", "z.in"),
-        Load("z_pg", [128, 2 * KB, 2 * STATE], pg, "f.qkv", "g.in"),
+        Load("z_pg", [128, 2 * KB, 2 * STATE], pg, "f.qkv", "g.out"),
     ]
     return out + [Load("z_wo", [128, HEADS, D], [((every,) * 3, tiles("w_o"))], "z.proj", "z.out")]
 
~~~

The z_pg cycle should be gone, because no tile of g.proj to g.out can share its bytes. The 8192 bytes per partition likely fit in these stages. The kernel likely passes; the remaining risk is another order that the first deadlock hid, such as z_z's last jobs in z.in or the memory plan.

~~~text
tile_stack_deberta_fastc_griffin_zamba.py: 50 modules, 2082 lines
Relative error of output 0 in the simulator: 3.491e-03
Relative error of output 1 in the simulator: 4.755e-03
Relative error of output 2 in the simulator: 7.027e-03
Relative error of output 3 in the simulator: 8.076e-03
1 passed
~~~

## Why

The change pops 1 + 2 + 8 = 11 fold jobs before g_inproj.project, against 4 + 5 + 12 = 21 in the source before it. With KB = 1024 // 128 = 8, jobs 9 to 16 read z_pg, so five of them came after project. src/zamba/plan.py:38 still ended z_pg at g.in, and the build stopped: g_side_0, needed by I-3061 (inproj.py:61), waited for the bytes of w_z_pg_0, while the fold.py:12 matmul I-3691 waited for earlier matmuls to start. Moving only that end to g.out let the check pass with the new counts; no run separates the share of each lowered count.

To carry away: in these versions z_pg's g.in end held with all its jobs popped before project and failed with five popped after it, and the g.out end held with those five late.

Read before the verdict: src/common/stream.py:1-80, src/common/kit.py:1-75, src/schedule.py:48-127, src/zamba/inputs.py:1-70, src/common/fold.py:1-60, src/griffin/inproj.py:1-60, src/common/arena.py:1-80, src/griffin/plan.py:1-58.
